# Will this change to a Trainium2 kernel pass its check?

The kernel runs 3 model parts in a row (electra, cnx2, lstm) on the 8 cores of one Trainium2 chip. It is written with Tile and Bass and kept as a source tree under src/, which a build step joins into one file. The check builds it, runs it in the instruction-level simulator with the race detector on, and compares the outputs with a reference. The source before the change passes.

## The change

~~~diff
--- a/src/cnx2/layer.py
+++ b/src/cnx2/layer.py
@@ -9,6 +9,8 @@
         if i in work:
             work[i]()
     s.meet(env.nc.scalar, env.nc.vector)
+    for e in (env.nc.scalar, env.nc.vector):
+        s.need(e, "e_mix_sent", "e_shards")
     for b in range(2):
         conv.norm(env, s, conv.conv(env, s, b, lambda k: k % 4 if b == 0 else k))
         conv.share(env, s, h_mail)
@@ -24,9 +26,9 @@
         spin(env, s, (1, 0), 2)
         ffn.up(env, s, b)
         response.share(env, s, b, z_mail)
-        spin(env, s, (3, 0), 2)
         if b == 0:
             prepare.diagonals(env, s, 1, 3, 5)
+        spin(env, s, (3, 0), 2)
         s.need(env.nc.tensor, "c_gs")
         pause(3 * b + 1, z_mail)
         spin(env, s, (3, 0), 2)
--- a/src/common/constants.py
+++ b/src/common/constants.py
@@ -20,6 +20,7 @@
     s.done(s.dve, s.dve.n, "half", "ones", "zeros", "part", "mean32", "eps5", "eps6", "tiny")
     nc.gpsimd.memset(a["edges"][:], 1.0)
     z = s.pool(nc.gpsimd.memset(a["e_brow"][:], 0.0))
+    s.note("e_brow", (s.pool, z))
     s.pool.hold(nc.gpsimd, z)
     nc.gpsimd.memset(a["edges"][:, 0:1], 0.0)
     z = s.pool(nc.gpsimd.memset(a["edges"][:, 8:9], 0.0))
--- a/src/common/map.py
+++ b/src/common/map.py
@@ -14,6 +14,7 @@
     bridge = a.stack(state, electra.CONSTS + electra.BRIDGE)
     work = max(a.stack(bridge, electra.FRONT), a.stack(bridge, electra.BACK), a.stack(state, cnx2.WORK))
     cweights = a.stack(work, cnx2.WEIGHTS)
+    a.stack(cweights - nbytes(*cnx2.WEIGHTS[-1][1:]), electra.SHARDS)
     assert a.stack(work, lstm.POST) <= cweights
     end = a.stack(cweights, lstm.RECUR + lstm.STORED)
     assert end <= TOTAL
--- a/src/electra/ffn.py
+++ b/src/electra/ffn.py
@@ -30,10 +30,10 @@
     for line, m in evac:
         line.hold(nc.tensor, m)
     env.stream.hold(nc.tensor, "e_brow")
+    s.need(nc.tensor, "e_wup")
     done = []
     for g in range(4):
         bank = s.take(BANKS[g])
-        env.stream.hold(nc.tensor, "e_wup", first=g + 1)
         for i in range(GROUP):
             m, ps = GROUP * g + i, bank[:, 128 * i:128 * i + KEEP]
             nc.tensor.matmul(ps, lhsT=a["e_brow"][:, 128 * m:128 * m + 128], rhs=a["ones"][:, 0:KEEP], start=True, stop=False)
@@ -52,8 +52,8 @@
 def down(env, s, hid):
     nc, a, vec, pe, pool = env.nc, env.arena, env.arena["e_vec"], s.pe, s.pool
     parts = []
+    s.need(nc.tensor, "e_wdown")
     for half in range(2):
-        env.stream.hold(nc.tensor, "e_wdown", first=half + 1)
         ps = s.take((0, half))[0:KEEP, 0:HALF]
         for k in range(16):
             if half == 0 and k % GROUP == 0:
--- /dev/null
+++ b/src/electra/gather.py
@@ -0,0 +1,15 @@
+from src.common.exchange import Mail
+class Weights:
+    def __init__(self, env):
+        self.env, self.mails = env, {n: Mail(env, f"e_w{n}") for n in ("o", "up", "down")}
+    def send(self, s, name):
+        a, shard, mail = self.env.arena, self.env.arena[f"e_s{name}"], self.mails[name]
+        self.env.stream.hold(self.env.nc.gpsimd, f"e_s{name}")
+        rows, width = shard.shape
+        dst = a[f"e_w{name}"][0:rows].rearrange("p k c -> p (k c)").rearrange("p (r f) -> p r f", f=width)
+        s.note(f"e_w{name}", (mail.arrived, mail.send(self.env, dst, shard[:], "repeat", "R p f -> S p R f")))
+    def close(self, s):
+        for n, mail in self.mails.items():
+            mail.close(s, [f"e_w{n}"], [f"e_s{n}"])
+        s.note("e_shards", *((mail.sent, mail.sent.n) for mail in self.mails.values()))
+
--- a/src/electra/layer.py
+++ b/src/electra/layer.py
@@ -1,22 +1,27 @@
 from src.cnx2 import prepare as cnx2
-from src.electra import attend, ffn, leave, loads, qkv, rows
+from src.common import columns
+from src.electra import attend, ffn, gather, leave, loads, qkv, rows
 from src.lstm import prepare as lstm
-def run(env, s, small, behind_mix, behind_wo, by_pool):
-    issue, groups = env.stream.issue, env.stream.issue_groups
+def run(env, s, beside, behind_mix, behind_wo, by_pool):
+    issue, groups, weights = env.stream.issue, env.stream.issue_groups, gather.Weights(env)
     env.stream.hold(env.nc.sync, "e_x", first=1)
-    issue(s, loads.second(env) + small)
+    issue(s, loads.shards(env) + loads.residual(env) + loads.rows(env) + columns.loads(env, "e_stage", loads.vectors(env)))
+    s.need(env.nc.sync, "e_brow")
+    issue(s, loads.brow(env) + beside)
+    weights.send(s, "o")
+    weights.send(s, "up")
     qkv.run(env, s)
     attend.run(env, s)
-    issue(s, loads.third(env) + behind_mix(), gate=s.board["e_mix_sent"][0])
+    weights.send(s, "down")
+    weights.close(s)
+    issue(s, behind_mix(), gate=s.board["e_mix_sent"][0])
     rows.between(env, s)
-    groups(s, env.nc.gpsimd, *by_pool(0))
+    groups(s, env.nc.gpsimd, *by_pool())
     marks = rows.mix_out(env, s)
     issue(s, behind_wo(), gate=(s.pe, s.pe.n))
     hid = ffn.up(env, s, marks, lambda: cnx2.diagonals(env, s, 0, 3, 7))
     lstm.initial_rows(env, s)
-    groups(s, env.nc.gpsimd, *by_pool(1))
     marks = ffn.down(env, s, hid)
-    groups(s, env.nc.gpsimd, *by_pool(2))
     leave.turn(env, s, marks)
     cnx2.cols(env, s, 1, (2, 0))
     lstm.initial(env, s, (2, 1))
--- a/src/electra/loads.py
+++ b/src/electra/loads.py
@@ -13,19 +13,16 @@
     return [env.ins[f"electra_{n}"] for n in ("g_a", "b_a", "g_m", "b_m")]
 def rows(env):
     a, ins = env.arena, env.ins
-    out = [Load("e_rows", a["e_rows"][0:1, i, :], ins[f"electra_{n}"].unsqueeze(0)) for i, n in enumerate(("b_o", "g_a", "b_a", "b_down", "g_m", "b_m"))]
-    return out + [Load("e_brow", a["e_brow"][0:1, :], ins["electra_b_up"].unsqueeze(0))]
-def second(env):
+    return [Load("e_rows", a["e_rows"][0:1, i, :], ins[f"electra_{n}"].unsqueeze(0)) for i, n in enumerate(("b_o", "g_a", "b_a", "b_down", "g_m", "b_m"))]
+def brow(env):
+    return [Load("e_brow", env.arena["e_brow"][0:1, :], env.ins["electra_b_up"].unsqueeze(0))]
+def shards(env):
     a, ins = env.arena, env.ins
-    up = ins["electra_w_up"].rearrange("(k p) c -> p k c", p=128)
-    return [Load("e_wo", a["e_wo"][0:64, :, :], ins["electra_w_o"].rearrange("(h e) d -> e h d", e=64)),
-            *[Load("e_wup", a["e_wup"][:, :, 512 * g:512 * g + 512], up[:, :, 512 * g:512 * g + 512]) for g in range(4)]]
+    return [Load("e_so", a["e_so"][:], ins["electra_w_o"]), Load("e_sup", a["e_sup"][:], ins["electra_w_up"]),
+            Load("e_sdown", a["e_sdown"][:].rearrange("p (k c) -> p k c", k=2), ins["electra_w_down"].rearrange("(k p) c -> p k c", p=128))]
 def residual(env):
-    x, res, pid = env.ins["electra_x"], env.arena["e_res"], env.pid["pool"]
+    x, res, pid = env.ins["electra_x"], env.arena["e_res"], env.pid["sp"]
     return [Load("e_res", res[0:WIN - HALO, :], x[bass.ds(pid * B_ROWS + 253, WIN - HALO), :]),
             Load("e_res", res[WIN - HALO:WIN, :], x[bass.ds((pid * B_ROWS + 304) % 640, HALO), :]),
             Load("e_res", res[WIN:KEEP, :], x[bass.ds(pid * A_ROWS, A_ROWS), :])]
-def third(env):
-    a, down = env.arena, env.ins["electra_w_down"].rearrange("(k p) c -> p k c", p=128)
-    return [Load("e_wdown", a["e_wdown"][:, :, 256 * h:256 * h + 256], down[:, :, 256 * h:256 * h + 256]) for h in range(2)]
 
--- a/src/electra/plan.py
+++ b/src/electra/plan.py
@@ -21,6 +21,7 @@
     ("e_t", (KEEP, D), F32), ("e_stats", (KEEP, 24), F32), ("e_nx", (KEEP, D), BF16),
     ("e_nT", (128, 4, KEEP), BF16), ("e_hid", (128, 16, KEEP), BF16),
 ]
+SHARDS = [("e_so", (64, D), BF16), ("e_sup", (128, 1024), BF16), ("e_sdown", (128, 1024), BF16)]
 ROWS = [("e_rows", (1, 6, D), BF16)]
 KEPT = [("e_y0", (KEEP, D), BF16), ("e_y0all", (KEEP, HEADS, D), BF16)]
 
--- a/src/electra/rows.py
+++ b/src/electra/rows.py
@@ -47,13 +47,13 @@
 def mix_out(env, s):
     nc, a, vec, x1, pe, pool = env.nc, env.arena, env.arena["e_vec"], env.arena["e_x1"], s.pe, s.pool
     parts = []
-    env.stream.hold(nc.tensor, "e_wo", "e_res")
+    env.stream.hold(nc.tensor, "e_res")
     bank = [s.take((0, half))[0:KEEP, 0:HALF] for half in range(2)]
     for half in range(2):
         cols = slice(HALF * half, HALF * half + HALF)
         nc.tensor.matmul(bank[half], lhsT=a["ident"][0:KEEP, 0:KEEP], rhs=a["e_res"][:, cols], start=True, stop=False)
         nc.tensor.matmul(bank[half], lhsT=a["ones"][0:1, 0:KEEP], rhs=a["e_rows"][0:1, 0, cols], start=False, stop=False)
-    s.need(nc.tensor, "e_mixR")
+    s.need(nc.tensor, "e_wo", "e_mixR")
     for half in range(2):
         for h in range(HEADS):
             mm = nc.tensor.matmul(bank[half], lhsT=a["e_mixR"][:, h, :], rhs=a["e_wo"][:, h, HALF * half:HALF * half + HALF], start=False, stop=h == HEADS - 1)
--- a/src/lstm/layer.py
+++ b/src/lstm/layer.py
@@ -19,7 +19,7 @@
 STORES = {6: "e_y0all", 7: "l_y1r"}
 QUARTERS = {2: 1, 3: 1, 4: 1, 5: 1}
 SPINS = {0: 2, 1: 1, 2: 1, 3: 4, 4: 1, 5: 3, 7: 1}
-def run(env, s):
+def run(env, s, loads):
     mails = {n: Mail(env, f"l_{n}") for n in ("x0", "x1", "p0", "p1", "p2", "p3", "o0", "o1", "o2", "o3")}
     posts = [Post(env, s, g, steps, mails[f"x{g % 2}"], mails[f"p{g}"], mails[f"o{g}"], g == 3) for g, steps in enumerate(TILES)]
     rec, y0 = Recurrence(env, s), leave.Share(env)
@@ -27,6 +27,7 @@
     rows.gather(env, s)
     for i in range(STEPS):
         step(env, s, rec, posts, i, y0)
+        env.stream.issue(s, loads[i] if i < len(loads) else [], gate=(s.dve, rec.copied))
         if i in STORES:
             s.done(s.dve, rec.copied, STORES[i])
     rec.close()
--- a/src/lstm/loads.py
+++ b/src/lstm/loads.py
@@ -28,5 +28,5 @@
     up = ins["lstm_w_mup"].rearrange("(r s q) c -> r q s c", r=8, s=SLOTS, q=16)
     out += [Load("l_wmup", a["l_wmup"][r:128:8, :, :], up[r]) for r in range(8)]
     down = ins["lstm_w_mdown"].rearrange("(m p) c -> p m c", p=128)
-    return out + [Load("l_wmdown", a["l_wmdown"][:, m, :], down[:, m, :]) for m in range(3)]
+    return out + [Load("l_wmdown", a["l_wmdown"][:, :, 256 * n:256 * n + 256], down[:, :, 256 * n:256 * n + 256]) for n in range(6)]
 
--- a/src/main.py
+++ b/src/main.py
@@ -5,6 +5,7 @@
     columns, rows, vector = (None, ALL), (ALL, None), (ALL,)
     return {
         **{f"electra_w_{n}": columns for n in "qkv"}, **{f"electra_b_{n}": vector for n in "qkv"},
+        "electra_w_o": rows, "electra_w_up": (("core_a", "core_b"), "hbm"), "electra_w_down": rows,
         **{f"cnx2_{n}{b}": s for b in range(2) for n, s in (("w_up", columns), ("b_up", vector), ("grn", vector), ("w_down", rows))},
         "lstm_w_mup": columns, "lstm_b_mup": vector, "lstm_w_o": columns, "lstm_b_o": vector, "lstm_w_mdown": rows, "lstm_b_mdown": vector,
     }
--- a/src/schedule.py
+++ b/src/schedule.py
@@ -1,6 +1,6 @@
 from src.cnx2 import layer as cnx2
 from src.cnx2 import loads as cloads
-from src.common import columns, constants, exchange
+from src.common import constants, exchange
 from src.common.lines import section
 from src.common.map import place
 from src.electra import layer as electra
@@ -19,7 +19,6 @@
     constants.build(env, s, 3072)
     exchange.hello(env, s)
     env.read_core_index("pool")
-    groups(s, nc.gpsimd, eloads.residual(env), eloads.rows(env), columns.loads(env, "e_stage", eloads.vectors(env)))
 def run(env):
     place(env.arena)
     constants.identity(env)
@@ -27,16 +26,16 @@
         start(env, s)
         thin = lambda queue, a, b: lloads.w_back(env, queue)[a:b]
         w0, w1 = (cloads.weights(env, b) for b in range(2))
-        mlp = lloads.mlp(env)
-        wo, up, md, w_in = mlp[0:8], mlp[8:16], mlp[16:19], lloads.w_in(env)
-        electra.run(env, s, cloads.small(env, 0) + w_in[0:2] + thin("sp", 0, 5),
-                    lambda: w0[0:1] + thin("sp", 5, 18) + lloads.initial(env), lambda: up + lloads.mlp_small(env),
-                    lambda i: ((lloads.state(env), cloads.small(env, 1)), (thin("pool", 18, 28),), (thin("pool", 28, 32),))[i])
-        pauses = [w0[1:] + wo[0:3], w1[0:1] + w_in[2:4], w1[1:] + w_in[4:6], w_in[6:8] + wo[3:5], wo[5:8] + md, []]
+        w_in, mlp = lloads.w_in(env), lloads.mlp(env)
+        wo, up, md = mlp[0:8], mlp[8:16], mlp[16:22]
+        electra.run(env, s, cloads.small(env, 0) + thin("sp", 0, 12),
+                    lambda: w0[0:1] + thin("sp", 12, 32) + lloads.initial(env) + w_in[0:2], lambda: up + lloads.mlp_small(env),
+                    lambda: (lloads.state(env), cloads.small(env, 1)))
+        pauses = [w0[1:] + wo[0:2], w1[0:1] + w_in[2:4], w1[1:] + w_in[4:6], w_in[6:8] + wo[2:4], wo[4:8] + md[0:4], []]
         work = {1: lambda: lprepare.mlp_columns(env, s), 2: lambda: (lprepare.mlp_bias(env, s), lprepare.mlp_gain(env, s, range(6))),
                 3: lambda: lprepare.mlp_gain(env, s, range(6, 12))}
         cnx2.run(env, s, pauses, work)
-        posts = lstm.run(env, s)
+        posts = lstm.run(env, s, [md[4:6]])
         banks = [b[:] for b in env.arena.banks]
         for line in (s.pe, s.act, s.dve):
             s.done(line, line.n, *banks)
~~~

## Review

The change moves three Electra weights to sharded loads plus a mail between cores; the new Weights class uses src/common/exchange.py. How do Mail.send and Mail.close count arrivals and sends?

~~~text
$ cat -n src/common/exchange.py | sed -n '1,28p'
1	from src.common.lines import Line
2	ARRIVED = 16
3	class Mail:
4	    def __init__(self, env, name, renew=False):
5	        self.name, self.renew, self.outs = name, renew, []
6	        self.arrived = Line(env.tc, f"{name}_in", ARRIVED, fresh=True)
7	        env.transfers.append(self.arrived)
8	        self.own(env)
9	    def own(self, env):
10	        self.sent = Line(env.tc, f"{self.name}_out{len(self.outs) or ''}", env.nc.gpsimd.remote_dma_broadcast_local_sem_inc)
11	        self.outs.append(self.sent)
12	        env.transfers.append(self.sent)
13	    def send(self, env, dst, src, kind, pattern, **sizes):
14	        if self.renew and self.sent.n:
15	            self.own(env)
16	        env.nc.gpsimd.remote_dma_broadcast_einops(dst, src, self.arrived.sem, self.sent.sem, sizes=sizes or None, **{kind: pattern})
17	        self.arrived.n += ARRIVED
18	        self.sent.n += self.sent.step
19	        return self.arrived.n
20	    def close(self, s, dst, src):
21	        s.done(self.arrived, self.arrived.n, *dst)
22	        for sent in self.outs:
23	            s.done(sent, sent.n, *src)
24	def hello(env, s):
25	    a, mail = env.arena, Mail(env, "hello")
26	    s.need(env.nc.gpsimd, "half")
27	    mail.send(env, a["hello"][:].rearrange("p (r f) -> p r f", f=1), a["half"][0:1, 0:1], "repeat", "R p f -> S p R f")
28	    mail.close(s, ["hello"], ["half"])
~~~

exchange.py imports src/common/lines.py, the other file the change leans on. What do need and hold wait on?

~~~text
$ cat -n src/common/lines.py | sed -n '1,59p'
1	from contextlib import contextmanager
2	class Line:
3	    def __init__(self, tc, name, step=1, fresh=False):
4	        self.sem, self.step, self.n, self.name = tc.alloc_semaphore(name, fresh=fresh), step, 0, name
5	    def __call__(self, inst):
6	        inst.then_inc(self.sem, self.step)
7	        self.n += self.step
8	        return self.n
9	    def hold(self, engine, mark):
10	        engine.wait_ge(self.sem, mark)
11	class Section:
12	    def __init__(self, env, done):
13	        self.env, self.done_at, self.board, self.credit, self.settled = env, done, {}, {}, set()
14	        self.pe, self.act, self.dve, self.pool = env.lines
15	    def done(self, line, mark, *names):
16	        whole = [self.env.arena[n][:] if isinstance(n, str) else self.env.arena.pair_of(n) for n in names]
17	        self.done_at.setdefault((line.sem, mark), []).extend(whole)
18	    def settle(self, engine, *keep):
19	        last, kept = {}, {line.sem.num for line in (*self.env.lines, *keep)}
20	        for line in self.env.transfers:
21	            if line.n and line.sem.num not in kept:
22	                last[line.sem.num] = (line.sem, line.n)
23	                self.settled.add(line.sem.num)
24	        for sem, mark in self.env.stream.ends():
25	            last[sem.num] = (sem, mark)
26	        for sem, mark in last.values():
27	            engine.wait_ge(sem, mark)
28	        dropped = [self.done_at.pop(key) for key in list(self.done_at) if key[0].num in last]
29	        listed = {t.tensor.name for tensors in self.done_at.values() for t in tensors}
30	        bare = {t.tensor.name: t for tensors in dropped for t in tensors if t.tensor.name not in listed}
31	        self.done_at.setdefault((self.pe.sem, self.pe.n), []).extend(bare.values())
32	    def close_lines(self):
33	        for line in (*self.env.lines, *self.env.transfers):
34	            if line.n and line.sem.num not in self.settled:
35	                self.done_at.setdefault((line.sem, line.n), [])
36	    def note(self, name, *marks):
37	        self.board[name] = marks
38	    def need(self, engine, *names):
39	        for name in names:
40	            for line, mark in self.board[name]:
41	                line.hold(engine, mark)
42	    def meet(self, *engines):
43	        for engine in engines:
44	            for line in self.env.lines:
45	                line.hold(engine, line.n)
46	    def give(self, bank, line, mark):
47	        self.credit[bank] = (line, mark)
48	    def take(self, bank):
49	        if bank in self.credit:
50	            line, mark = self.credit.pop(bank)
51	            line.hold(self.env.nc.tensor, mark)
52	        return self.env.arena.banks[bank[0]][:, bank[1], :]
53	@contextmanager
54	def section(env, name):
55	    done = {}
56	    with env.tc.tile_critical(name=name, done=done):
57	        sec = Section(env, done)
58	        yield sec
59	        sec.close_lines()
~~~

These lines show that a mail counts 16 on arrived and one step on sent per send, and that need waits on board marks while hold waits on one mark. The lines file left open where tiles lie in SBUF. Which lists does map.py stack on one base?

~~~text
$ cat -n src/common/map.py | sed -n '1,19p'
1	from src.cnx2 import plan as cnx2
2	from src.common import constants
3	from src.common.arena import TOTAL, nbytes
4	from src.electra import plan as electra
5	from src.lstm import plan as lstm
6	def place(a):
7	    small = a.stack(0, constants.PLAN + cnx2.CONSTS + cnx2.SHARED + lstm.CONSTS)
8	    weights = a.stack(small, electra.WEIGHTS)
9	    assert a.stack(small, lstm.MLP + lstm.POST_ROWS) <= weights
10	    kept = a.stack(weights, electra.KEPT + cnx2.MAIL + cnx2.KEPT)
11	    state = a.stack(kept, lstm.STATE)
12	    a.stack(kept + nbytes(*lstm.STATE[0][1:]), lstm.LAST)
13	    a.stack(kept + sum(nbytes(*t[1:]) for t in lstm.STATE[0:3]) + 1024, electra.ROWS)
14	    bridge = a.stack(state, electra.CONSTS + electra.BRIDGE)
15	    work = max(a.stack(bridge, electra.FRONT), a.stack(bridge, electra.BACK), a.stack(state, cnx2.WORK))
16	    cweights = a.stack(work, cnx2.WEIGHTS)
17	    assert a.stack(work, lstm.POST) <= cweights
18	    end = a.stack(cweights, lstm.RECUR + lstm.STORED)
19	    assert end <= TOTAL
~~~

The placement in map.py needs the tensor lists. Which Electra tensors stand in each list, and with what shapes?

~~~text
$ cat -n src/electra/plan.py | sed -n '1,25p'
1	from src.common.arena import BF16, F32
2	from src.electra.config import D, E, HEADS, KEEP
3	WEIGHTS = [
4	    ("e_wqk", (128, 4, 128), BF16), ("e_wv", (128, 4, 64), BF16), ("e_wo", (128, HEADS, D), BF16),
5	    ("e_wup", (128, 4, 2048), BF16), ("e_wdown", (128, 16, D), BF16),
6	    ("e_brow", (128, 2048), BF16),
7	]
8	CONSTS = [
9	    ("e_bqk", (128, 1), BF16), ("e_bqk32", (128, 1), F32), ("e_bv", (64, 1), BF16), ("e_bv32", (64, 1), F32),
10	    ("e_vec", (KEEP, 3, D), BF16),
11	    ("e_res", (KEEP, D), BF16), ("e_stage", (16, 128), BF16), ("col_a", (128, 16), F32),
12	]
13	BRIDGE = [
14	    ("e_mixT", (64, 648), BF16), ("e_mixR", (128, HEADS, KEEP), BF16), ("e_x1", (KEEP, D), F32), ("e_bias", (KEEP, D), F32), ("e_mv", (KEEP, 8), F32),
15	]
16	FRONT = [
17	    ("e_x", (128, 5, D), BF16), ("e_xT", (128, 4, 640), BF16), ("e_qT", (128, 640), BF16), ("e_kT", (128, 640), BF16),
18	    ("e_v", (128, 5, E), BF16), ("e_p", (128, 2, 640), BF16), ("e_pT", (128, 2, 5, 128), BF16), ("e_max", (128, 8), F32), ("e_sum", (128, 8), F32),
19	]
20	BACK = [
21	    ("e_t", (KEEP, D), F32), ("e_stats", (KEEP, 24), F32), ("e_nx", (KEEP, D), BF16),
22	    ("e_nT", (128, 4, KEEP), BF16), ("e_hid", (128, 16, KEEP), BF16),
23	]
24	ROWS = [("e_rows", (1, 6, D), BF16)]
25	KEPT = [("e_y0", (KEEP, D), BF16), ("e_y0all", (KEEP, HEADS, D), BF16)]
~~~

The new SHARDS list is based on the last entry of cnx2.WEIGHTS. Which tensors does the cnx2 plan list in WORK and WEIGHTS, and with what shapes?

~~~text
$ cat -n src/cnx2/plan.py | sed -n '1,17p'
1	from src.cnx2.config import CH, COLS, HK, KT, MT, OWN, POS, TAPS, WIN
2	from src.common.arena import BF16, F32
3	WEIGHTS = [(f"c_{n}{b}", s, BF16) for b in range(2) for n, s in (
4	    ("wup", (128, KT, 384)), ("wdown", (128, MT, CH)), ("diag", (128, TAPS * KT, 128)))]
5	CONSTS = [(f"c_{n}{b}", s, d) for b in range(2) for n, s, d in (
6	    ("stage", (COLS, 128), BF16), ("col", (128, COLS), F32), ("colb", (128, COLS), BF16), ("bup", (128, MT), F32), ("lsb", (128, KT), F32))]
7	SHARED = [("c_xb", (128, KT, WIN), BF16)]
8	WORK = [
9	    ("c_x", (128, KT, WIN), F32), ("c_u", (128, KT, OWN), BF16), ("c_sq", (128, KT, OWN), BF16), ("c_c", (128, KT, OWN), F32),
10	    ("c_mean", (128, OWN), F32), ("c_std", (128, OWN), F32), ("c_rstd", (128, OWN), F32),
11	    ("c_h0", (128, HK * OWN), BF16), ("c_h1", (128, HK * OWN), BF16), ("c_hid", (128, MT, POS), BF16), ("c_junk", (128, MT, POS), BF16),
12	    ("c_ssq", (128, 4), F32), ("c_size", (128, 3), F32), ("c_sizes", (128, 8, 3), F32), ("c_gs", (128, 4), F32), ("c_den", (128, 4), F32),
13	    ("c_scale", (128, 4), F32), ("c_junk2", (128, 24), F32),
14	    ("c_send", (128, 2, 8, HK * WIN), BF16), ("c_recv", (128, 2, 8, HK * WIN), BF16),
15	]
16	MAIL = [("c_hall0", (128, 8, HK * OWN), BF16), ("c_hall1", (128, 8, HK * OWN), BF16)]
17	KEPT = [("c_y1", (128, 2, HK * OWN), BF16), ("y1all", (128, 2, 8, HK * OWN), BF16), ("y1t", (128, KT, POS), BF16)]
~~~

The plans show that SHARDS are stacked at the start of c_diag1, the last entry of cnx2.WEIGHTS. Hazards are open: c_diag1 written over a shard still being sent, e_brow loaded before its memset, and e_w* overwritten by MLP loads. The order of the cnx2 layer decides when c_diag1 is written and when the new wait on e_shards stands. In which order do pauses, works, spins and diagonals come there?

~~~text
$ cat -n src/cnx2/layer.py | sed -n '1,46p'
1	from src.cnx2 import conv, ffn, finish, prepare, response
2	from src.common.exchange import Mail
3	from src.common.pe import spin
4	def run(env, s, loads, work):
5	    h_mail, y_mail = ([Mail(env, f"c_{n}{h}", renew=h == 1) for h in range(2)] for n in "hy")
6	    z_mail = Mail(env, "c_z", renew=True)
7	    def pause(i, mail):
8	        env.stream.issue(s, loads[i], gate=(mail.sent, mail.sent.n))
9	        if i in work:
10	            work[i]()
11	    s.meet(env.nc.scalar, env.nc.vector)
12	    for b in range(2):
13	        conv.norm(env, s, conv.conv(env, s, b, lambda k: k % 4 if b == 0 else k))
14	        conv.share(env, s, h_mail)
15	        if b == 0:
16	            finish.enter(env, s)
17	        finish.residual(env, s, b)
18	        prepare.fold_up(env, s, b)
19	        if b == 0:
20	            prepare.diagonals(env, s, 1, 0, 3)
21	        pause(3 * b, h_mail[1])
22	        spin(env, s, (1, 0), 3)
23	        s.need(env.nc.tensor, f"c_wup{b}")
24	        spin(env, s, (1, 0), 2)
25	        ffn.up(env, s, b)
26	        response.share(env, s, b, z_mail)
27	        spin(env, s, (3, 0), 2)
28	        if b == 0:
29	            prepare.diagonals(env, s, 1, 3, 5)
30	        s.need(env.nc.tensor, "c_gs")
31	        pause(3 * b + 1, z_mail)
32	        spin(env, s, (3, 0), 2)
33	        response.scale(env, s)
34	        ffn.down(env, s, b, y_mail)
35	        if b == 0:
36	            prepare.diagonals(env, s, 1, 5, 7)
37	        spin(env, s, (3, 1), 3)
38	        pause(3 * b + 2, y_mail[1])
39	        finish.add(env, s, b == 1)
40	    for h in range(2):
41	        s.need(env.nc.gpsimd, f"c_y1{h}")
42	        m = h_mail[h].send(env, env.arena["y1all"][:, h, :, :], env.arena["c_y1"][:, h, :], "repeat", "R p f -> S p R f")
43	        s.note(f"y1all{h}", (h_mail[h].arrived, m))
44	        h_mail[h].close(s, [f"c_hall{h}", "y1all"], [f"c_h{h}", "c_y1"])
45	        y_mail[h].close(s, ["c_recv"], ["c_send"])
46	    z_mail.close(s, ["c_sizes"], ["c_ssq"])
~~~

The split of l_wmdown by columns and its last two loads issued inside the recurrence are a further hazard. Where does the LSTM layer stand against the readers of l_wmdown?

~~~text
$ cat -n src/lstm/layer.py | sed -n '1,80p'
1	from concourse import mybir
2	from src.common import tables
3	from src.common.exchange import Mail
4	from src.common.pe import spin
5	from src.electra import leave
6	from src.lstm import prepare, rows
7	from src.lstm.config import SLOTS, STEPS, TILES
8	from src.lstm.post import Post
9	from src.lstm.recur import Recurrence
10	Act = mybir.ActivationFunctionType
11	PLAN = {
12	    4: ["0.project"], 5: ["0.flip", "0.share_x"], 6: ["0.scale", "0.up"], 7: ["0.turn", "0.down0"], 8: ["0.down12", "0.share_parts", "1.project"],
13	    9: ["1.flip", "1.share_x", "0.total"], 10: ["0.share_out", "1.scale", "1.up"], 11: ["2.project", "1.down0"],
14	}
15	TAIL = ["3.project", "2.flip", "2.share_x", "3.flip", "3.share_x", "sqrt", "1.down12", "x 1.share_parts", "2.scale", "2.up", "3.scale", "3.up_a",
16	        "2.turn", "3.up_b", "2.down", "2.share_parts", "3.turn", "3.down", "3.share_parts", "1.total", "1.share_out", "2.total", "2.share_out",
17	        "3.total", "3.share_out"]
18	RESIDUAL = {1: 0, 2: 1, 7: 2, 9: 3}
19	STORES = {6: "e_y0all", 7: "l_y1r"}
20	QUARTERS = {2: 1, 3: 1, 4: 1, 5: 1}
21	SPINS = {0: 2, 1: 1, 2: 1, 3: 4, 4: 1, 5: 3, 7: 1}
22	def run(env, s):
23	    mails = {n: Mail(env, f"l_{n}") for n in ("x0", "x1", "p0", "p1", "p2", "p3", "o0", "o1", "o2", "o3")}
24	    posts = [Post(env, s, g, steps, mails[f"x{g % 2}"], mails[f"p{g}"], mails[f"o{g}"], g == 3) for g, steps in enumerate(TILES)]
25	    rec, y0 = Recurrence(env, s), leave.Share(env)
26	    tables.warm(env, s, Act.Sigmoid)
27	    rows.gather(env, s)
28	    for i in range(STEPS):
29	        step(env, s, rec, posts, i, y0)
30	        if i in STORES:
31	            s.done(s.dve, rec.copied, STORES[i])
32	    rec.close()
33	    for name in TAIL:
34	        if name == "sqrt":
35	            tables.warm(env, s, Act.Sqrt)
36	            continue
37	        if name == "3.project":
38	            rec.mails[(STEPS - 1) % 2].arrived.hold(env.nc.tensor, rec.arrived[STEPS])
39	        if name.startswith("x "):
40	            s.need(env.nc.gpsimd, "x3")
41	        stage(posts, name.removeprefix("x "))
42	    s.settle(env.nc.scalar, *(p.o_mail.arrived for p in posts), y0.mail.arrived)
43	    return posts
44	def stage(posts, name):
45	    g, what = name.split(".")
46	    getattr(posts[int(g)], what)()
47	def step(env, s, rec, posts, i, y0):
48	    nc = env.nc
49	    if i == 0:
50	        env.stream.hold(nc.tensor, "l_bin", "l_win", "l_wback")
51	        s.need(nc.tensor, "part", "l_start")
52	        rec.bias(0)
53	        rec.gates_h(0, stop=False)
54	        s.need(nc.tensor, "y1t_first0")
55	        rec.gates_x(0, (0, 1, 2, 6, 7, 8))
56	        s.need(nc.tensor, "y1t_first1")
57	        rec.ready = s.pe(rec.gates_x(0, (3, 4, 5, 9, 10, 11), stop=True))
58	        s.need(nc.tensor, "y1t")
59	    else:
60	        rec.gates_h(i)
61	        for e in (nc.vector, nc.gpsimd):
62	            rec.mails[(i - 1) % 2].arrived.hold(e, rec.arrived[i])
63	        next(p for p in posts if i - 1 in p.steps).keep(i - 1)
64	    rec.cell(i)
65	    if i + 1 < STEPS:
66	        rec.bias(i + 1)
67	        rec.gates_x(i + 1, range(0, 5))
68	    else:
69	        stage(posts, "1.turn")
70	        spin(env, s, (0, 0), 1)
71	    rec.share(i)
72	    for _ in range(QUARTERS.get(i, 0)):
73	        y0.quarter(s)
74	    if i + 1 < STEPS:
75	        rec.gates_x(i + 1, range(5, SLOTS))
76	    for name in PLAN.get(i, []):
77	        stage(posts, name)
78	    if i in (1, 2):
79	        prepare.mlp_sums(env, s, range(6) if i == 1 else range(6, 12), (3, 0))
80	    if i in SPINS:
~~~

Where do l_wmdown, and e_wo, e_wup, e_wdown appear?

~~~text
$ grep -rnE 'wmdown|e_wo|e_wup|e_wdown|e_mixT|e_mix_sent|"c_x"|hello|e_s(o|up|down)' src
src/electra/layer.py:10:    issue(s, loads.third(env) + behind_mix(), gate=s.board["e_mix_sent"][0])
src/electra/rows.py:50:    env.stream.hold(nc.tensor, "e_wo", "e_res")
src/electra/rows.py:59:            mm = nc.tensor.matmul(bank[half], lhsT=a["e_mixR"][:, h, :], rhs=a["e_wo"][:, h, HALF * half:HALF * half + HALF], start=False, stop=h == HEADS - 1)
src/electra/rows.py:62:    s.done(pe, pe.n, "e_mixR", "e_wo", "e_res", "e_rows", "ident")
src/electra/plan.py:4:    ("e_wqk", (128, 4, 128), BF16), ("e_wv", (128, 4, 64), BF16), ("e_wo", (128, HEADS, D), BF16),
src/electra/plan.py:5:    ("e_wup", (128, 4, 2048), BF16), ("e_wdown", (128, 16, D), BF16),
src/electra/plan.py:14:    ("e_mixT", (64, 648), BF16), ("e_mixR", (128, HEADS, KEEP), BF16), ("e_x1", (KEEP, D), F32), ("e_bias", (KEEP, D), F32), ("e_mv", (KEEP, 8), F32),
src/electra/ffn.py:36:        env.stream.hold(nc.tensor, "e_wup", first=g + 1)
src/electra/ffn.py:41:                mm = nc.tensor.matmul(ps, lhsT=a["e_wup"][:, k, 128 * m:128 * m + 128], rhs=a["e_nT"][:, k, :], start=False, stop=k == 3)
src/electra/ffn.py:48:    s.done(pe, pe.n, "e_wup", "e_brow", "e_nT")
src/electra/ffn.py:56:        env.stream.hold(nc.tensor, "e_wdown", first=half + 1)
src/electra/ffn.py:61:            mm = nc.tensor.matmul(ps, lhsT=a["e_hid"][:, k, :], rhs=a["e_wdown"][:, k, HALF * half:HALF * half + HALF], start=k == 0, stop=k == 15)
src/electra/ffn.py:69:    s.done(pe, pe.n, "e_hid", "e_wdown")
src/electra/loads.py:21:    return [Load("e_wo", a["e_wo"][0:64, :, :], ins["electra_w_o"].rearrange("(h e) d -> e h d", e=64)),
src/electra/loads.py:22:            *[Load("e_wup", a["e_wup"][:, :, 512 * g:512 * g + 512], up[:, :, 512 * g:512 * g + 512]) for g in range(4)]]
src/electra/loads.py:30:    return [Load("e_wdown", a["e_wdown"][:, :, 256 * h:256 * h + 256], down[:, :, 256 * h:256 * h + 256]) for h in range(2)]
src/electra/attend.py:11:    nc, a, ident, mix = env.nc, env.arena, env.arena["ident"], env.arena["e_mixT"]
src/electra/attend.py:93:    s.note("e_mix_sent", (mail.sent, mail.sent.n))
src/electra/attend.py:94:    mail.close(s, ["e_mixR"], ["e_mixT"])
src/electra/attend.py:96:    s.done(dve, dve.n, "e_max", "e_sum", "e_bv32", "e_mixT")
src/cnx2/plan.py:9:    ("c_x", (128, KT, WIN), F32), ("c_u", (128, KT, OWN), BF16), ("c_sq", (128, KT, OWN), BF16), ("c_c", (128, KT, OWN), F32),
src/cnx2/finish.py:8:    pool(nc.gpsimd.tensor_copy(out=a["c_x"][:, 0:4, :], in_=xb[:, 0:4, :]))
src/cnx2/finish.py:9:    s.note("c_x", (pool, pool(nc.gpsimd.tensor_copy(out=a["c_x"][:, 4:6, :], in_=xb[:, 0:2, :]))))
src/cnx2/finish.py:11:    nc, a, pool, x = env.nc, env.arena, s.pool, env.arena["c_x"]
src/cnx2/finish.py:12:    s.need(nc.gpsimd, "c_x", f"c_lsb{b}")
src/cnx2/finish.py:17:    s.done(pool, pool.n, "c_x", "c_xb", f"c_lsb{b}", "edge")
src/cnx2/finish.py:19:    nc, a, dve, x = env.nc, env.arena, s.dve, env.arena["c_x"]
src/cnx2/finish.py:43:        s.note("c_x", (dve, m))
src/cnx2/finish.py:45:    s.done(dve, dve.n, "c_x", "c_y1" if last else "c_xb")
src/schedule.py:20:    exchange.hello(env, s)
src/common/constants.py:5:    ("half", (128, 4), F32), ("eps5", (128, 1), F32), ("eps6", (128, 1), F32), ("tiny", (128, 1), F32), ("edge", (128, 2), F32), ("edges", (128, 9), F32), ("warm", (1, 32), F32), ("hello", (1, 8), F32),
src/common/constants.py:16:    for name in ("e_qT", "e_kT", "e_mixR", "e_wo"):
src/common/exchange.py:24:def hello(env, s):
src/common/exchange.py:25:    a, mail = env.arena, Mail(env, "hello")
src/common/exchange.py:27:    mail.send(env, a["hello"][:].rearrange("p (r f) -> p r f", f=1), a["half"][0:1, 0:1], "repeat", "R p f -> S p R f")
src/common/exchange.py:28:    mail.close(s, ["hello"], ["half"])
src/lstm/plan.py:4:MLP = [("l_wmup", (128, SLOTS, MID), BF16), ("l_wmdown", (128, 3, H), BF16), ("l_wo", (128, SLOTS, UNITS), BF16)]
src/lstm/post.py:165:        self.env.stream.hold(nc.tensor, "l_wmdown")
src/lstm/post.py:173:                mm = nc.tensor.matmul(ps, lhsT=a["l_hid"][:, i, m, 0:r], rhs=a["l_wmdown"][:, m, 512 * n:512 * n + 512], start=m == 0, stop=m == 2)
src/lstm/post.py:185:        s.done(s.pe, s.pe.n, "l_hid", "l_wmdown")
(41 lines in all)
~~~

The size of c_diag1 depends on constants. What values does the cnx2 config file give?

~~~text
$ grep -rnE . src/cnx2/config.py
1:POS, CH, HID = 384, 768, 3072
2:OWN, HALO = 48, 3
3:WIN = OWN + 2 * HALO
4:KT, MT = CH // 128, 3
5:TAPS = 7
6:EPS, GRN_EPS = 1e-6, 1e-6
7:COL = {"taps": 0, "g": 42, "b": 48, "ls": 54, "b_down": 60, "b_up": 66, "grn": 69}
8:COLS = 72
9:HK = KT // 2
10:PAD = HALO
~~~

The e_mixT tile is read by the mix mail and lies under cnx2.WORK. How does the end of attend.py send it, and which lines guard it?

~~~text
$ cat -n src/electra/attend.py | sed -n '60,97p'
60	        mx = a.banks[3][0:64, n % 2, 0:128]
61	        pe.hold(nc.vector, mixed[n])
62	        at = HALO + 128 * (t - 2) if t >= 2 else A_AT + 128 * t
63	        kept[n] = dve(nc.vector.tensor_scalar(out=mix[:, at:at + 128], in0=mx, scalar1=a["e_bv32"][:], scalar2=None, op0=Op.add))
64	        s.give(bank, dve, kept[n])
65	    s.need(nc.tensor, "e_qk", "e_v", "e_pad")
66	    scores(0)
67	    scores(1)
68	    peak(0)
69	    soften(0)
70	    peak(1)
71	    for n in range(TILES + 2):
72	        if n + 1 < TILES:
73	            soften(n + 1)
74	        if n + 2 < TILES:
75	            scores(n + 2)
76	        if n < TILES:
77	            normalize(n)
78	            turn(n)
79	        if n + 2 < TILES:
80	            peak(n + 2)
81	        if n >= 2:
82	            keep(n - 2)
83	        if 0 < n <= TILES:
84	            combine(n - 1)
85	        if n == 4:
86	            dve.hold(nc.gpsimd, kept[2])
87	            pool.hold(nc.gpsimd, zeros)
88	            mail.send(env, a["e_mixR"][0:64, :, 0:WIN], windows(mix[:], 0, B_ROWS, 8, WIN), "rearrange", "R e S t -> S e R t")
89	    dve.hold(nc.gpsimd, kept[TILES - 1])
90	    b = mail.send(env, a["e_mixR"][0:64, :, WIN:KEEP], windows(mix[:], A_AT, A_ROWS, 8, A_ROWS), "rearrange", "R e S t -> S e R t")
91	    tables.warm(env, s, Act.Sqrt)
92	    s.note("e_mixR", (mail.arrived, b))
93	    s.note("e_mix_sent", (mail.sent, mail.sent.n))
94	    mail.close(s, ["e_mixR"], ["e_mixT"])
95	    s.done(pe, pe.n, "e_qT", "e_kT", "e_v", "e_p", "e_pT")
96	    s.done(dve, dve.n, "e_max", "e_sum", "e_bv32", "e_mixT")
97	    s.done(act, act.n, "e_pT", "e_p")
~~~

e_mixT at state+4544 to 5840 lies under c_h1 and c_hid (c_h1 from 4480, c_hid from 4768). The reader of l_wmdown is at lines 165 to 185 of src/lstm/post.py. When does it hold the loads, for which calls of down, and which columns does each call read?

~~~text
$ cat -n src/lstm/post.py | sed -n '138,190p'
138	        z, mv = a["l_zf"][0:r, :], a["l_mv"][0:r, i, :]
139	        m2 = s.dve(nc.vector.scalar_tensor_tensor(out=z, in0=a["l_sums"][0:r, :], scalar=mv[:, 0:1], in1=ps, op0=Op.mult, op1=Op.add))
140	        s.give(self.banks["up"], s.dve, m2)
141	        s.dve.hold(nc.vector, m2)
142	        z = s.dve(nc.vector.tensor_scalar_mul(a["l_z"][0:r, i, :], z, mv[:, 2:3]))
143	        self.note("z", (s.dve, z))
144	        s.done(s.pe, m, "l_X", "l_wmup")
145	        s.done(s.dve, z, "l_z", "l_zf", "l_mv", "l_sums")
146	    def turn(self):
147	        a, nc, s, r, i = self.a, self.nc, self.s, self.r, self.ring
148	        ps = s.take(self.banks["turn"])[:, 0:3 * r].rearrange("p (m r) -> p m r", m=3)
149	        self.need(nc.tensor, "z")
150	        for m in range(3):
151	            mm = transpose(self.env, ps[:, m, :], a["l_z"][0:r, i, 128 * m:128 * m + 128], a["ident"][0:r, 0:r])
152	        mark = s.pe(mm)
153	        self.note("turned", (s.pe, mark))
154	        s.pe.hold(nc.scalar, mark)
155	        s.need(nc.scalar, "l_bmup")
156	        self.before("hid_read", nc.scalar, 2)
157	        for m in range(3):
158	            h = s.act(nc.scalar.activation(a["l_hid"][:, i, m, 0:r], ps[:, m, :], Act.Relu, bias=a["l_bmup"][:, m:m + 1]))
159	            self.note(f"hid{m}_", (s.act, h))
160	        s.give(self.banks["turn"], s.act, h)
161	        s.done(s.pe, mark, "l_z", "ident")
162	        s.done(s.act, h, "l_hid", "l_bmup")
163	    def down(self, ns=range(3)):
164	        a, nc, s, r, i = self.a, self.nc, self.s, self.r, self.ring
165	        self.env.stream.hold(nc.tensor, "l_wmdown")
166	        for e in (nc.scalar, nc.vector):
167	            self.before("p_sent", e, 2)
168	        for n in ns:
169	            bank = self.banks["down"][n]
170	            ps = s.take(bank)[0:r, :]
171	            for m in range(3):
172	                self.need(nc.tensor, f"hid{m}_")
173	                mm = nc.tensor.matmul(ps, lhsT=a["l_hid"][:, i, m, 0:r], rhs=a["l_wmdown"][:, m, 512 * n:512 * n + 512], start=m == 0, stop=m == 2)
174	            m = s.pe(mm)
175	            out = a["l_psend"][0:r, i, 512 * n:512 * n + 512]
176	            if n == 1:
177	                s.pe.hold(nc.scalar, m)
178	                mark = (s.act, s.act(nc.scalar.activation(out, ps, Act.Copy)))
179	            else:
180	                s.pe.hold(nc.vector, m)
181	                mark = (s.dve, s.dve(nc.vector.tensor_copy(out=out, in_=ps)))
182	            self.note(f"part{n}_", mark)
183	            s.give(bank, *mark)
184	        self.note("hid_read", (s.pe, m))
185	        s.done(s.pe, s.pe.n, "l_hid", "l_wmdown")
186	        s.done(s.act, s.act.n, "l_psend")
187	        s.done(s.dve, s.dve.n, "l_psend")
188	    def down0(self):
189	        self.down([0])
190	    def down12(self):
~~~

post.py line 165 holds all issued l_wmdown loads, and down0 is first at step 7, after md[4:6] at step 0. The writers into c_h1, c_hid and the other work tiles before the wait on e_mix_sent are still to be seen. Which engines write a conv, ffn or response tile in src/cnx2?

~~~text
$ grep -rnE 'nc\.(vector|scalar|gpsimd|any)\.[a-z_]+\(|s\.meet' src/cnx2
src/cnx2/layer.py:11:    s.meet(env.nc.scalar, env.nc.vector)
src/cnx2/response.py:13:    m = s.act(nc.scalar.activation(a["c_size"][:], a["c_ssq"][:, 0:MT], Act.Sqrt, bias=a["tiny"][:]))
src/cnx2/response.py:15:    gs = s.pool(nc.gpsimd.tensor_tensor(out=a["c_gs"][:, 0:MT], in0=a["c_size"][:], in1=a[f"c_col{b}"][:, COL["grn"]:COL["grn"] + MT], op=Op.mult))
src/cnx2/response.py:24:    m = act(nc.scalar.activation(a["c_sizes"][:], a["c_sizes"][:], Act.Sqrt, bias=a["tiny"][:]))
src/cnx2/response.py:29:    m = dve(nc.vector.tensor_scalar(out=a["c_junk2"][:], in0=bank[:, 0:24], scalar1=1.0, scalar2=GRN_EPS, op0=Op.mult, op1=Op.add, accum_out=den[:, 0:1]))
src/cnx2/response.py:32:    m = dve(nc.vector.reciprocal(den[:, 1:2], den[:, 0:1]))
src/cnx2/response.py:35:    m = dve(nc.vector.tensor_scalar(out=sc[:, 0:MT], in0=a["c_gs"][:, 0:MT], scalar1=den[:, 1:2], scalar2=1.0, op0=Op.mult, op1=Op.add))
src/cnx2/response.py:38:    s.note("c_hid_0", (dve, dve(nc.vector.tensor_scalar_mul(hid[:, 0, :], hid[:, 0, :], sc[:, 0:1]))))
src/cnx2/response.py:39:    s.note("c_hid_1", (act, act(nc.scalar.activation(hid[:, 1, :], hid[:, 1, :], Act.Copy, scale=sc[:, 1:2]))))
src/cnx2/response.py:40:    s.note("c_hid_2", (dve, dve(nc.vector.tensor_scalar_mul(hid[:, 2, :], hid[:, 2, :], sc[:, 2:3]))))
src/cnx2/conv.py:27:    copied = [(act, act(nc.scalar.activation(half("c_u", 0), us[0], Act.Copy)))]
src/cnx2/conv.py:29:    copied.append((dve, dve(nc.vector.tensor_copy(out=half("c_u", 1), in_=us[1]))))
src/cnx2/conv.py:39:    m = dve(nc.vector.tensor_scalar(out=mean[:], in0=total, scalar1=1.0 / CH, scalar2=None, op0=Op.mult))
src/cnx2/conv.py:45:        m = dve(nc.vector.tensor_tensor(out=half("c_c", h), in0=us[h], in1=repeat(mean[:], HK), op=Op.subtract))
src/cnx2/conv.py:48:        m = act(nc.scalar.activation(half("c_sq", h), half("c_c", h), Act.Square))
src/cnx2/conv.py:54:    m = act(nc.scalar.activation(std[:], squares, Act.Sqrt, scale=1.0 / CH, bias=a["eps6"][:]))
src/cnx2/conv.py:57:    m = dve(nc.vector.reciprocal(rstd[:], std[:]))
src/cnx2/conv.py:61:        s.note(f"c_h{h}", (dve, dve(nc.vector.tensor_tensor(out=out, in0=half("c_c", h), in1=repeat(rstd[:], HK), op=Op.mult))))
src/cnx2/finish.py:8:    pool(nc.gpsimd.tensor_copy(out=a["c_x"][:, 0:4, :], in_=xb[:, 0:4, :]))
src/cnx2/finish.py:9:    s.note("c_x", (pool, pool(nc.gpsimd.tensor_copy(out=a["c_x"][:, 4:6, :], in_=xb[:, 0:2, :]))))
src/cnx2/finish.py:13:    m = pool(nc.gpsimd.tensor_tensor(out=x[:], in0=x[:], in1=spread(a[f"c_lsb{b}"][:], WIN), op=Op.add))
src/cnx2/finish.py:15:    pool(nc.gpsimd.tensor_scalar(out=x[:, :, 0:HALO], in0=x[:, :, 0:HALO], scalar1=a["edge"][:, 0:1], scalar2=None, op0=Op.mult))
src/cnx2/finish.py:16:    s.note("c_x'", (pool, pool(nc.gpsimd.tensor_scalar(out=x[:, :, WIN - HALO:], in0=x[:, :, WIN - HALO:], scalar1=a["edge"][:, 1:2], scalar2=None, op0=Op.mult))))
src/cnx2/finish.py:32:            marks.append(dve(nc.vector.tensor_tensor(out=y, in0=ps[:, :, HALO:HALO + OWN], in1=xs[:, :, HALO:HALO + OWN], op=Op.add)))
src/cnx2/finish.py:36:            marks.append(dve(nc.vector.tensor_tensor(out=a["c_xb"][:, HK * h:HK * h + HK, :], in0=ps, in1=xs, op=Op.add)))
src/cnx2/finish.py:41:        m = dve(nc.vector.tensor_tensor(out=xs, in0=ps, in1=xs, op=Op.add))
src/cnx2/ffn.py:30:        g = act(nc.scalar.activation(a["c_hid"][:, m, :], ps[m], Act.Gelu_apprx_tanh, bias=a[f"c_bup{b}"][:, m:m + 1]))
src/cnx2/ffn.py:33:        q = dve(nc.vector.scalar_tensor_tensor(out=a["c_junk"][:, m, :], in0=a["c_hid"][:, m, :], scalar=1.0, in1=a["c_hid"][:, m, :], op0=Op.mult, op1=Op.mult, accum_out=a["c_ssq"][:, m:m + 1]))
src/cnx2/ffn.py:59:            evac.append((act, act(nc.scalar.activation(dst, src, Act.Copy, scale=ls[:, k:k + 1]))))
src/cnx2/ffn.py:62:            evac.append((dve, dve(nc.vector.tensor_scalar_mul(dst, src, ls[:, k:k + 1]))))
src/cnx2/prepare.py:8:    m = s.dve(nc.vector.tensor_tensor(out=a[f"c_lsb{b}"][:], in0=col[:, COL["ls"]:COL["ls"] + KT], in1=col[:, COL["b_down"]:COL["b_down"] + KT], op=Op.mult))
src/cnx2/prepare.py:14:        m = s.dve(nc.vector.tensor_tensor(out=a[f"c_diag{b}"][:, KT * j:KT * j + KT, :], in0=repeat(a["ident"][:], KT),
~~~

src/cnx2 writes c_h1 on vector and c_hid on scalar and vector, both after the new waits; pool writes c_x, below e_mixT. The descriptor limit of the rings and the semaphore limit stayed without a number and are weighed as open. Does the changed kernel pass the check?

## Verdict

1. Change: e_wo, e_wup and e_wdown now come as shards, broadcast by pool; loads move between queues; l_wmdown is split by columns.
2. Layout: row shards of 64 and 256 rows, and the up shard (core_a, core_b rows, hbm columns), match the slices of 512 and 1024 columns. Readers on tensor now need the arrived count, 16 for one send per mail.
3. Shard memory: 1024 + 2048 + 2048 = 5120 bytes at the start of c_diag1 (7 * 6 * 128 * 2 = 10752). prepare.py line 14 writes it on vector, after the new need of e_shards.
4. e_mixT: state+4544 to 5840, under c_h1 and c_hid. These were likely ordered through the load of e_wdown gated on e_mix_sent; now scalar and vector, their writers (conv.py 61, ffn.py 30, response.py 38 to 40), wait directly. Pool writes c_x, which ends at 1296.
5. e_brow: sync waits for the pool memset before the load; the issue of ungated loads ahead of it closes no cycle.
6. l_wmup is gated on PE after mix_out; l_wmdown and l_wo come after ffn.down's reads, behind the meet.
7. md[4:6] is issued at step 0; post.py line 165 holds all six loads from step 7 on.
8. Weighs most: the reuse in 3 and 4, closed. Open: ring and semaphore limits, whose numbers were not read; likely sufficient.

Forecast: passes.

## The check

~~~text
tile_stack_electra_cnx2_lstm.py: 42 modules, 1755 lines
Relative error of output 0 in the simulator: 4.166e-03
Relative error of output 1 in the simulator: 5.172e-03
Relative error of output 2 in the simulator: 6.131e-03
1 passed
~~~

## What the pass rests on

The changed kernel passed. One wait that weighed most in the verdict is the need of e_shards before c_diag1 is written over the shards. Does the kernel fail in the race detector when that wait goes and the one on e_mix_sent stays?

The need of e_shards holds scalar and vector until the three weight broadcasts have finished reading e_so, e_sup and e_sdown. These lie in the first 5120 bytes of c_diag1, which prepare.diagonals writes on vector. The arrivals that tensor awaits show that this core's copies have landed, not that its own sends to the other seven cores are done reading. Without the wait nothing that was read orders the send's read before the vector write, so a data race should be reported there.

~~~diff
--- a/src/cnx2/layer.py
+++ b/src/cnx2/layer.py
@@ -10,7 +10,7 @@
             work[i]()
     s.meet(env.nc.scalar, env.nc.vector)
     for e in (env.nc.scalar, env.nc.vector):
-        s.need(e, "e_mix_sent", "e_shards")
+        s.need(e, "e_mix_sent")
     for b in range(2):
         conv.norm(env, s, conv.conv(env, s, b, lambda k: k % 4 if b == 0 else k))
         conv.share(env, s, h_mail)
~~~

Data race: the race detector should name a RaceCondition between the vector write of c_diag1 in src/cnx2/prepare.py line 14 and a remote broadcast's read of e_so, e_sup or e_sdown.

~~~text
tile_stack_electra_cnx2_lstm.py: 42 modules, 1755 lines
E   concourse.bass_interp.WorkerRaceCondition: Worker process crashed during simulation: 1 (exit code 1), 2 (exit code 1), 3 (exit code 1), 4 (exit code 1), 5 (exit code 1), 6 (exit code 1), 7 (exit code 1), 8 (exit code 1)
E   Worker 1 raised bass_rust.RaceCondition: Single-core race (core 0)
E   WRITE(timed_kernel/c_diag1_218) without proper synchronization with prior op READ(timed_kernel/e_so_219) that updates e_wo_out to 16, but this WRITE only waited on e_wo_out >= 0. The prior op reads the source of core 0's remote-DMA group 1: 2 of 8 directions arrived; core 0 semaphore 126: arrival value 2, this WRITE is ordered after 16; core 7 semaphore 126: arrival value 12, this WRITE is ordered after 0 (semaphore values counted in increments since the start of the program).
E   Prior Instruction I-335 :  PL RemoteDMABroadcastHostgenTriggerAnt wait:S[load2]>=16 out=[dt.bfloat16@timed_kernel/e_wo_129_set:[[4096, 64], [1, 4096]]] in=[dt.bfloat16@timed_kernel/e_so_219_set:[[512, 64], [1, 512]]] contiguous_bytes=1024 remote_sem=126 remote_sem_name=e_wo_in local_sem_update=SyncUpdate(sync_type='semaphore', id=127, ant_name='e_wo_out', update_mode='sem-add-imm', update_value=16, update_reg=None) src_stride_d=0 src_stride_i=262144 src_stride_j=0 dst_stride_s=1024 dst_stride_i=262144 dst_stride_j=0 dim_i=64 dim_j=1 dst_shared=False cce=0 cce_dtype=0 replica_group_size=8 port_peer_only=False  layer=timed_kernel
E   Current Instruction I-1246 : DVE TensorTensor out=[dt.bfloat16@timed_kernel/c_diag1_218_set:[[5376, 128], [1, 768]]] in=[dt.bfloat16@timed_kernel/ident_96_set:[[128, 128], [0, 6], [1, 128]], dt.bfloat16@timed_kernel/c_colb1_116_set:[[72, 128], [1, 6], [0, 128]]] op=AluOpType.mult  update:S[dve]++1 layer=timed_kernel
E   Prior READ AP: PhysicalAccessPattern(ap=[[512, 64], [1, 512]], offset=0, dtype=dt.bfloat16, dynamic_ap_info=None, memref='timed_kernel/e_so_219', memsetref='timed_kernel/e_so_219_set', shape_register=None, bass_ap=None)
E   Current WRITE AP: PhysicalAccessPattern(ap=[[5376, 128], [1, 768]], offset=0, dtype=dt.bfloat16, dynamic_ap_info=None, memref='timed_kernel/c_diag1_218', memsetref='timed_kernel/c_diag1_218_set', shape_register=None, bass_ap=None)
E   Shadow view of prior READ:25
E   Shadow view of current WRITE:845
E   Prior Instruction Traceback:
E     File "test_sim_stack_electra_cnx2_lstm.py", line 1161, in test_tile_stack_electra_cnx2_lstm
E       _rtest()
E     File "test_sim_stack_electra_cnx2_lstm.py", line 867, in test_tile_stack_electra_cnx2_lstm
E       _ret = tile_stack_electra_cnx2_lstm_kernel(tc, ins, outs)
E     File "src/main.py:14, in tile_stack_electra_cnx2_lstm_kernel
E       schedule__run(common_env__Env(tc, ins, outs))
E     File "src/schedule.py:31, in schedule__run
E       electra_layer__run(env, s, cnx2_loads__small(env, 0) + thin("sp", 0, 12),
E     File "src/electra/layer.py:11, in electra_layer__run
E       weights.send(s, "o")
E     File "src/electra/gather.py:10, in send
E       s.note(f"e_w{name}", (mail.arrived, mail.send(self.env, dst, shard[:], "repeat", "R p f -> S p R f")))
E     File "src/common/exchange.py:16, in send
E       env.nc.gpsimd.remote_dma_broadcast_einops(dst, src, self.arrived.sem, self.sent.sem, sizes=sizes or None, **{kind: pattern})
E     File "concourse/bass.py", line 830, in remote_dma_broadcast_einops
E   Current Instruction Traceback:
E     File "test_sim_stack_electra_cnx2_lstm.py", line 1161, in test_tile_stack_electra_cnx2_lstm
E       _rtest()
E     File "test_sim_stack_electra_cnx2_lstm.py", line 867, in test_tile_stack_electra_cnx2_lstm
E       _ret = tile_stack_electra_cnx2_lstm_kernel(tc, ins, outs)
E     File "src/main.py:14, in tile_stack_electra_cnx2_lstm_kernel
E       schedule__run(common_env__Env(tc, ins, outs))
E     File "src/schedule.py:37, in schedule__run
E       cnx2_layer__run(env, s, pauses, work)
E     File "src/cnx2/layer.py:22, in cnx2_layer__run
E       cnx2_prepare__diagonals(env, s, 1, 0, 3)
E     File "src/cnx2/prepare.py:14, in cnx2_prepare__diagonals
E       m = s.dve(nc.vector.tensor_tensor(out=a[f"c_diag{b}"][:, cnx2_config__KT * j:cnx2_config__KT * j + cnx2_config__KT, :], in0=common_views__repeat(a["ident"][:], cnx2_config__KT),
E   caused by RuntimeError: in instruction I-1246: OpDebugInfo(OpDebugInfoData { op_name: None, tensorizer_id: None, filename: Some("tile_stack_electra_cnx2_lstm.py"), lineno: Some(608), bass_funcname: Some("cnx2_prepare__diagonals"), kernel_name: Some("test_tile_stack_electra_cnx2_lstm:timed_kernel"), 
E   (The other workers' errors are in this exception's `raised`, and on stderr.)
1 failed
~~~

## Why

In src/common/map.py the shards e_so, e_sup and e_sdown share bytes with c_diag1, which prepare.diagonals writes on vector. The change notes the three sent counts as e_shards and makes scalar and vector need them in src/cnx2/layer.py before the first such write. With e_shards removed and e_mix_sent kept, worker 1 raised RaceCondition: the write of c_diag1 had waited only on e_wo_out >= 0, while the broadcast that reads e_so brings it to 16. The message names e_so alone; the runs do not isolate e_sup, e_sdown, the scalar wait, e_mix_sent, the e_brow wait or the split of l_wmdown. In these runs, vector's write over the bytes of a weight broadcast's source passed with a wait on the sent counts ahead of it, and raced when that wait was taken away.

Read before the verdict: src/common/exchange.py:1-28, src/common/lines.py:1-59, src/common/map.py:1-19, src/electra/plan.py:1-25, src/cnx2/plan.py:1-17, src/cnx2/layer.py:1-46, src/lstm/layer.py:1-80, src/electra/attend.py:60-97, src/lstm/post.py:138-190.
